# Will this change to a Trainium2 kernel pass its check?

The kernel runs 3 model parts in a row (nemotron, olmoe, olmo) on the 8 cores of one Trainium2 chip. It is written with Tile and Bass and kept as a source tree under src/, which a build step joins into one file. The check builds it, runs it in the instruction-level simulator with the race detector on, and compares the outputs with a reference. The source before the change passes.

## The change

~~~diff
--- a/src/common/stream.py
+++ b/src/common/stream.py
@@ -2,7 +2,7 @@
 from dataclasses import dataclass
 from src.common.arena import USABLE
 from src.common.types import BF16, BYTES, P
-RING = 8
+RING = 6
 PIECE = 2**19
 class Weights:
     def __init__(self, name, step, runs, run):
--- a/src/nemotron/plan.py
+++ b/src/nemotron/plan.py
@@ -67,8 +67,8 @@
     s, ins = p.stream, p.ins
     up = ins["nemotron_w_up"][:, :].rearrange("(j p) n -> p j n", p=P)
     for k in range(0, c.CH, UP_STEP):
-        s.load(f"n_wup{k // UP_STEP}", up[:, k : k + UP_STEP, :], (P, UP_STEP, c.FF), run=384)
+        s.load(f"n_wup{k // UP_STEP}", up[:, k : k + UP_STEP, :], (P, UP_STEP, c.FF))
     down = ins["nemotron_w_down"][:, :].rearrange("(j p) n -> p j n", p=P)
     for k in DOWN_ORDER:
-        s.load(f"n_wdn{k}", down[:, 3 * k : 3 * k + 3], (P, 3, c.D), run=512)
+        s.load(f"n_wdn{k}", down[:, 3 * k : 3 * k + 3], (P, 3, c.D), run=1024)
 
--- a/src/olmo/plan.py
+++ b/src/olmo/plan.py
@@ -52,8 +52,8 @@
     for n in ("gate", "up"):
         w = ins[f"olmo_w_{n}"][:, :].rearrange("(j p) n -> p j n", p=P)
         for k in range(4):
-            s.load(f"o_{n}{k}", w[:, 4 * k : 4 * k + 4], (P, 4, c.FF), run=512)
+            s.load(f"o_{n}{k}", w[:, 4 * k : 4 * k + 4], (P, 4, c.FF))
     w = ins["olmo_w_down"][:, :].rearrange("(j p) n -> p j n", p=P)
     for k in range(4):
-        s.load(f"o_down{k}", w[:, 2 * k : 2 * k + 2], (P, 2, c.D), run=512)
+        s.load(f"o_down{k}", w[:, 2 * k : 2 * k + 2], (P, 2, c.D), run=1024)
 
~~~

## Review

The diff lowers RING from 8 to 6 and changes the run argument of four s.load calls in src/common/stream.py, src/nemotron/plan.py and src/olmo/plan.py. How does src/common/stream.py use RING, PIECE and run, and which semaphores, slots or queues depend on them?

~~~text
$ cat -n src/common/stream.py | sed -n '1,80p'
1	from collections import deque
2	from dataclasses import dataclass
3	from src.common.arena import USABLE
4	from src.common.types import BF16, BYTES, P
5	RING = 8
6	PIECE = 2**19
7	class Weights:
8	    def __init__(self, name, step, runs, run):
9	        self.name, self.step, self.runs, self.run, self.tiles, self.bytes = name, step, runs, run, [], []
10	    def __call__(self, j, at, n=P):
11	        r, d = divmod(at, self.run)
12	        assert d + n <= self.run
13	        i = j // self.step * self.runs + r
14	        assert i < len(self.tiles), f"chunk {j} of {self.name} is not loaded"
15	        return self.tiles[i][:, j % self.step, d : d + n]
16	@dataclass
17	class Piece:
18	    weights: Weights
19	    src: object
20	    shape: tuple
21	class Stream:
22	    def __init__(self, tc, arena):
23	        self.tc, self.nc, self.arena = tc, tc.nc, arena
24	        self.waiting, self.live = deque(), {}
25	        self.ring = deque(tc.alloc_semaphore(f"stream{i}") for i in range(RING))
26	    def load(self, name, src, shape, run=None):
27	        run = run or shape[2]
28	        step = shape[1] if src is None else min(shape[1], max(1, PIECE // (run * BYTES[BF16] * P)))
29	        w = self.live[name] = Weights(name, step, shape[2] // run, run)
30	        for a in range(0, shape[1], step):
31	            b = min(a + step, shape[1])
32	            for r in range(0, shape[2], run):
33	                self.waiting.append(Piece(w, None if src is None else src[:, a:b, r : r + run], (P, b - a, run)))
34	    def pump(self):
35	        while self.waiting:
36	            w, shape = self.waiting[0].weights, self.waiting[0].shape
37	            n = shape[1] * shape[2] * BYTES[BF16]
38	            lo = self.arena.bytes.take(n, self.arena.floor, USABLE)
39	            if lo is None:
40	                return
41	            w.bytes.append((lo, lo + n))
42	            w.tiles.append(self.arena.raw(shape, BF16, lo, f"{w.name}_{len(w.tiles)}"))
43	            src = self.waiting.popleft().src
44	            if src is not None:
45	                sem = self.ring[0]
46	                self.ring.rotate(-1)
47	                with self.tc.tile_critical(name="load", done={(sem, 16): [w.tiles[-1]]}):
48	                    self.nc.sync.dma_start(out=w.tiles[-1][:], in_=src).then_inc(sem, 16)
49	    def done(self, *names):
50	        for name in names:
51	            for lo, hi in self.live.pop(name).bytes:
52	                self.arena.bytes.give(lo, hi)
53	        self.pump()
54	    def __getitem__(self, name):
55	        return self.live[name]
~~~

Stream.pump (lines 43-48) uses the RING semaphores in rotation, each load adding 16 and naming only its own tile in done. Line 28 turns run into a chunk step, and line 32 makes one piece per run. Hazards: two loads in flight on one semaphore; larger pieces failing to find arena room at lines 38-40; reads crossing a piece at line 12. Which places read these weights, set dimensions, or release them?

~~~text
$ grep -rnE 'wup|wdn|o_gate|o_up|o_down|stream|Stream|"o_|DOWN_ORDER|UP_STEP|FF =|FF:|\bD =|CH =|RING|USABLE|\.pump\(' src
src/nemotron/config.py:4:D = 3072
src/nemotron/config.py:5:CH = D // 128
src/nemotron/config.py:10:FF = 9216 // 8
src/nemotron/plan.py:57:UP_STEP = 3
src/nemotron/plan.py:58:DOWN_ORDER = (2, 0, 1)
src/nemotron/plan.py:60:    s, ins = p.stream, p.ins
src/nemotron/plan.py:67:    s, ins = p.stream, p.ins
src/nemotron/plan.py:69:    for k in range(0, c.CH, UP_STEP):
src/nemotron/plan.py:70:        s.load(f"n_wup{k // UP_STEP}", up[:, k : k + UP_STEP, :], (P, UP_STEP, c.FF), run=384)
src/nemotron/plan.py:72:    for k in DOWN_ORDER:
src/nemotron/plan.py:73:        s.load(f"n_wdn{k}", down[:, 3 * k : 3 * k + 3], (P, 3, c.D), run=512)
src/nemotron/ffn.py:5:from src.nemotron.plan import DOWN_ORDER, UP_STEP
src/nemotron/ffn.py:16:def stream_of(p, lane):
src/nemotron/ffn.py:19:    nc, a, n, x = p.nc, p.arena, lane.n, stream_of(p, lane)
src/nemotron/ffn.py:22:    weights = [p.stream[f"n_wup{k}"] for k in range(c.CH // UP_STEP)]
src/nemotron/ffn.py:23:    steps = [(lambda f, j=j: weights[j // UP_STEP](j % UP_STEP, P * f), x[:, j]) for j in range(c.CH)]
src/nemotron/ffn.py:27:        for turn, k in enumerate(DOWN_ORDER):
src/nemotron/ffn.py:39:    nc, x, w = p.nc, stream_of(p, lane), p.stream
src/nemotron/ffn.py:44:            matmul.chain(nc, ps[:, d], ((w[f"n_wup{j // UP_STEP}"](j % UP_STEP, at), x[:, j]) for j in range(c.CH)))
src/nemotron/ffn.py:71:    weights, part = [p.stream[f"n_wdn{k}"] for k in range(3)], a[lane("n_part")]
src/nemotron/ffn.py:74:    groups = [([step(3 * g + d) for d in range(3)], [hid[g], *weights[g].tiles]) for g in DOWN_ORDER]
src/nemotron/ffn.py:80:    nc, a, w = p.nc, p.arena, p.stream
src/nemotron/ffn.py:86:            matmul.chain(nc, ps[:, i], ((w[f"n_wdn{k // 3}"](k % 3, at), a[lane(f"n_hid{k // 3}")][:, k % 3]) for k in range(c.FT)))
src/nemotron/ffn.py:93:    names = [f"n_wup{k}" for k in range(c.CH // UP_STEP)] if what == "up" else [f"n_wdn{k}" for k in range(3)]
src/nemotron/ffn.py:94:    p.stream.done(*names)
src/nemotron/out_proj.py:5:    nc, a, w, n = p.nc, p.arena, p.stream, lane.n
src/nemotron/qkv.py:6:    w, k, d = p.stream, j // STEP, j % STEP
src/nemotron/qkv.py:37:    p.stream.done(*(f"n_w{n}{k}" for k in range(PARTS) for n in "qkv"))
src/schedule.py:9:from src.common.stream import Stream
src/schedule.py:63:    p.stream.pump()
src/schedule.py:114:    p.stream.done("n_wo")
src/schedule.py:131:    p.stream.done("e_wq", "e_wk", "e_wv")
src/schedule.py:147:    p.stream.done("e_wo")
src/schedule.py:150:    p.exchange.open("e_recvA", "x2A", "x2B", "o_stall", "o_mixall", "o_yall", "o_recv", "o_ffall")
src/schedule.py:154:    p.stream.done(*(f"e_down{e}" for e in range(4)))
src/schedule.py:175:    p = Program(tc, nc, ins, outs, arena, Stream(tc, arena), Filler(), gains, Exchange(tc, arena), Engines(tc))
src/common/arena.py:3:USABLE = 207 * 1024
src/common/arena.py:50:        self.bytes, self.floor, self.peak = Bytes(USABLE), 0, 0
src/common/stream.py:3:from src.common.arena import USABLE
src/common/stream.py:5:RING = 8
(171 lines in all)
~~~

From ffn.py lines 23, 44, 71 to 74 and 86: which column ranges are read from each weight, and does any read assume pieces of 512 or 384 columns?

~~~text
$ cat -n src/nemotron/ffn.py | sed -n '14,93p'
14	    s.wait("act", "dve", s.signal("dve", nc.vector.tensor_scalar(m[:, 2], m[:, 2], 0.0, None, ALU.max)))
15	    s.wait("dve", "act", s.signal("act", norms.rsqrt(p, m[:, 1], m[:, 2], 1.0, c.EPS, s)))
16	def stream_of(p, lane):
17	    return p.arena[lane("n_ugall")][:].rearrange("p r (i t) -> p (r i) t", i=c.TILES)
18	def up_fast(p, lane, banks, stat_bank):
19	    nc, a, n, x = p.nc, p.arena, lane.n, stream_of(p, lane)
20	    tiles = [a.psum(bank, (P, 3, lane.wide), F32, "up") for bank in banks]
21	    ps = a.psum(stat_bank, (P, 2, n), F32, "sums")
22	    weights = [p.stream[f"n_wup{k}"] for k in range(c.CH // UP_STEP)]
23	    steps = [(lambda f, j=j: weights[j // UP_STEP](j % UP_STEP, P * f), x[:, j]) for j in range(c.CH)]
24	    gw, temps = a["n_gw"], [a[lane(f"n_t{k}")] for k in range(2)]
25	    with Pipeline(p, "up") as s:
26	        full = s.grow(nc, tiles, steps, between=lambda j: statistics(p, lane, ps, s) if j == c.CH // 2 else None)
27	        for turn, k in enumerate(DOWN_ORDER):
28	            s.wait("dve", "pe", full[k])
29	            s.after("dve", nc.vector.tensor_copy(gw[:, 3 * k : 3 * k + 3], tiles[k][:, :, n:]))
30	            hidden(p, lane, tiles[k], 3 * k, turn, s)
31	            s.uses("act", a[lane(f"n_hid{k}")])
32	            s.uses("dve", tiles[k])
33	        s.uses("pe", a[lane("n_ugall")], a[lane("n_stall")], a["ones32"], *(t for w in weights for t in w.tiles))
34	        s.uses("dve", a[lane("n_mr")], gw, *temps)
35	        s.uses("act", a[lane("n_mr")], a[c.EPS], gw, *temps)
36	    a.release(lane("n_ugall"), lane("n_ug"), lane("n_st"), lane("n_stall"))
37	    release_temps(p, lane)
38	def up_slow(p, lane, banks, stat_bank):
39	    nc, x, w = p.nc, stream_of(p, lane), p.stream
40	    for turn, f0 in enumerate(range(0, c.FT, 3)):
41	        ps = p.arena.psum(banks[turn % len(banks)], (P, 3, lane.n), F32, "up")
42	        for d in range(3):
43	            at = P * (f0 + d)
44	            matmul.chain(nc, ps[:, d], ((w[f"n_wup{j // UP_STEP}"](j % UP_STEP, at), x[:, j]) for j in range(c.CH)))
45	        if turn == 0:
46	            statistics(p, lane, p.arena.psum(stat_bank, (P, 2, lane.n), F32, "sums"))
47	        hidden(p, lane, ps, f0, turn)
48	        yield
49	    release_temps(p, lane)
50	    p.arena.release(lane("n_ugall"), lane("n_ug"), lane("n_st"), lane("n_stall"), "n_gw")
51	def hidden(p, lane, ps, f0, turn, s=PLAIN):
52	    nc, a, n = p.nc, p.arena, lane.n
53	    mean, rstd, gw = a[lane("n_mr")][:, 0], a[lane("n_mr")][:, 1], a["n_gw"]
54	    t = a[lane(f"n_t{turn % 2}")]
55	    if turn >= 2:
56	        s.wait("dve", "act", s.marks[turn - 2])
57	    for d in range(3):
58	        ins = nc.vector.scalar_tensor_tensor(t[:, d], mean, gw[:, f0 + d, 0:1], ps[:, d, :n], ALU.mult, ALU.subtract, reverse1=True)
59	    s.after("dve", ins)
60	    s.wait("act", "dve", s.signal("dve", nc.vector.tensor_tensor(t[:], t[:], rstd.unsqueeze(1).to_broadcast((P, 3, n)), ALU.mult)))
61	    for d in range(3):
62	        ins = nc.scalar.activation(t[:, d], t[:, d], ACT.Relu, bias=gw[:, f0 + d, 1:2])
63	    s.after("act", ins)
64	    s.mark(turn, s.signal("act", nc.scalar.activation(a[lane(f"n_hid{f0 // 3}")][:], t[:], ACT.Square)))
65	def release_temps(p, lane):
66	    p.arena.release(lane("n_t0"), lane("n_t1"), lane("n_mr"))
67	def down_fast(p, lane, banks):
68	    a = p.arena
69	    n = 8 * c.TILES // len(banks)
70	    tiles = [a.psum(bank, (P, n, lane.n), F32, "down") for bank in banks]
71	    weights, part = [p.stream[f"n_wdn{k}"] for k in range(3)], a[lane("n_part")]
72	    hid = [a[lane(f"n_hid{k}")] for k in range(3)]
73	    step = lambda k: (lambda i: weights[k // 3](k % 3, P * i), hid[k // 3][:, k % 3])
74	    groups = [([step(3 * g + d) for d in range(3)], [hid[g], *weights[g].tiles]) for g in DOWN_ORDER]
75	    view = part[:].rearrange("p s (i t) -> p (s i) t", i=c.TILES)
76	    partial_sums(p, "down", tiles, groups, part, view)
77	    a.release(*(lane(f"n_hid{k}") for k in range(3)))
78	    send(p, lane)
79	def down_slow(p, lane, banks):
80	    nc, a, w = p.nc, p.arena, p.stream
81	    part = a[lane("n_part")][:].rearrange("p s (i t) -> p s i t", i=c.TILES)
82	    for s in range(8):
83	        ps = a.psum(banks[s % len(banks)], (P, c.TILES, lane.n), F32, "down")
84	        for i in range(c.TILES):
85	            at = P * (s * c.TILES + i)
86	            matmul.chain(nc, ps[:, i], ((w[f"n_wdn{k // 3}"](k % 3, at), a[lane(f"n_hid{k // 3}")][:, k % 3]) for k in range(c.FT)))
87	        yield
88	        matmul.copy_out(nc, s, part[:, s], ps[:])
89	    a.release(*(lane(f"n_hid{k}") for k in range(3)))
90	def send(p, lane):
91	    p.exchange.send(lane("n_recv"), p.arena[lane("n_part")][:], exchange.SCATTER)
92	def release(p, what):
93	    names = [f"n_wup{k}" for k in range(c.CH // UP_STEP)] if what == "up" else [f"n_wdn{k}" for k in range(3)]
~~~

The previous grep did not show the olmo readers of the tiles o_gate, o_up and o_down loaded in the diff of src/olmo/plan.py. Which lines of src/olmo read streamed weights, call done or set dimensions?

~~~text
$ grep -rnE 'stream|gate|up\b|down|FF|FT|^[A-Z]+ =|tiles|weights' src/olmo
src/olmo/config.py:1:B = 48
src/olmo/config.py:2:D = 2048
src/olmo/config.py:3:CH = D // 128
src/olmo/config.py:4:HEADS = 2
src/olmo/config.py:5:HD = 128
src/olmo/config.py:6:PAIRS = HEADS * B
src/olmo/config.py:7:PAST = 256
src/olmo/config.py:8:COLS = D // 8
src/olmo/config.py:9:TILES = COLS // 128
src/olmo/config.py:10:FF = 8192 // 8
src/olmo/config.py:11:FT = FF // 128
src/olmo/config.py:12:EPS = "eps6"
src/olmo/config.py:13:SCALE = 0.088388348
src/olmo/config.py:14:GROUP = 8
src/olmo/config.py:15:ALL = ("core_a", "core_b", "hbm")
src/olmo/config.py:16:GAINS = [("olmo_g_qn", COLS), ("olmo_g_kn", COLS), ("olmo_g_a2", D), ("olmo_g_m2", D)]
src/olmo/config.py:17:SPEC = {
src/olmo/config.py:26:    "olmo_w_gate": (None, ALL),
src/olmo/config.py:27:    "olmo_w_up": (None, ALL),
src/olmo/config.py:28:    "olmo_w_down": (ALL, None),
src/olmo/plan.py:4:BUFS = [
src/olmo/plan.py:29:    Buf("o_g", (P, c.FT, c.B), F32),
src/olmo/plan.py:30:    Buf("o_hid", (P, c.FT, c.B), BF16),
src/olmo/plan.py:42:    p.stream.load(f"o_{what}{g}", src, (P, c.GROUP * c.HEADS, 2 * P))
src/olmo/plan.py:44:    p.stream.load("o_kT", None, (P, c.PAIRS, 2 * P))
src/olmo/plan.py:48:        p.stream.load(f"o_w{n}", w, (P, c.CH, c.COLS))
src/olmo/plan.py:50:    s, ins = p.stream, p.ins
src/olmo/plan.py:52:    for n in ("gate", "up"):
src/olmo/plan.py:55:            s.load(f"o_{n}{k}", w[:, 4 * k : 4 * k + 4], (P, 4, c.FF), run=512)
src/olmo/plan.py:56:    w = ins["olmo_w_down"][:, :].rearrange("(j p) n -> p j n", p=P)
src/olmo/plan.py:58:        s.load(f"o_down{k}", w[:, 2 * k : 2 * k + 2], (P, 2, c.D), run=512)
src/olmo/attention.py:9:    ps, kT = a.psum(3, (P, 2, c.PAIRS), F32, "sT"), p.stream["o_kT"]
src/olmo/attention.py:15:    p.stream.done("o_kT")
src/olmo/attention.py:52:    nc, a, w = p.nc, p.arena, p.stream
src/olmo/ffn.py:2:from src.common.pipeline import grow_by_group, partial_sums
src/olmo/ffn.py:5:def up(p, banks):
src/olmo/ffn.py:6:    nc, a, w, x, g, hid = p.nc, p.arena, p.stream, p.arena["o_x16"], p.arena["o_g"], p.arena["o_hid"]
src/olmo/ffn.py:7:    sums = [a.psum(bank, (P, c.FT, c.B), F32, "gate_up") for bank in banks]
src/olmo/ffn.py:8:    for name, ps in zip(("gate", "up"), sums):
src/olmo/ffn.py:9:        weights = [w[f"o_{name}{k}"] for k in range(4)]
(57 lines in all)
~~~

The FFN of src/nemotron/ffn.py reads P-wide slices at multiples of P through Weights.__call__, and lines 33 and 74 pass the whole tiles list, so no 384 or 512 boundary is assumed there. olmo FF is 1024 and D is 2048, and src/olmo/ffn.py imports grow_by_group and partial_sums. Do the olmo readers group tiles by column piece?

~~~text
$ cat -n src/olmo/ffn.py | sed -n '1,50p'
1	from src.common import exchange
2	from src.common.pipeline import grow_by_group, partial_sums
3	from src.common.types import ACT, ALU, F32, P
4	from src.olmo import config as c
5	def up(p, banks):
6	    nc, a, w, x, g, hid = p.nc, p.arena, p.stream, p.arena["o_x16"], p.arena["o_g"], p.arena["o_hid"]
7	    sums = [a.psum(bank, (P, c.FT, c.B), F32, "gate_up") for bank in banks]
8	    for name, ps in zip(("gate", "up"), sums):
9	        weights = [w[f"o_{name}{k}"] for k in range(4)]
10	        step = lambda j, weights=weights: (lambda f: weights[j // 4](j % 4, P * f), x[:, j])
11	        groups = [([step(4 * k + d) for d in range(4)], [x, *weights[k].tiles]) for k in range(4)]
12	        for s, full in grow_by_group(p, "ffn_up", [ps], groups):
13	            if name == "gate":
14	                s.wait("act", "pe", full[0])
15	                s.signal("act", nc.scalar.activation(g[:], ps[:], ACT.Silu))
16	                s.uses("act", ps, g)
17	            else:
18	                s.wait("dve", "pe", full[0])
19	                s.signal("dve", nc.vector.tensor_tensor(hid[:], ps[:], g[:], ALU.mult))
20	                s.uses("dve", ps, g, hid)
21	        w.done(*(f"o_{name}{k}" for k in range(4)))
22	    a.release("o_x16", "o_g")
23	def down(p, banks):
24	    a, w = p.arena, p.stream
25	    tiles = [a.psum(bank, (P, c.CH // len(banks), c.B), F32, "down") for bank in banks]
26	    weights, hid, out = [w[f"o_down{k}"] for k in range(4)], a["o_hid"], a["o_part"]
27	    step = lambda j: (lambda i: weights[j // 2](j % 2, P * i), hid[:, j])
28	    groups = [([step(2 * k + d) for d in range(2)], [hid, *weights[k].tiles]) for k in range(4)]
29	    partial_sums(p, "ffn_down", tiles, groups, out, out[:].rearrange("p s (i b) -> p (s i) b", i=c.TILES))
30	    w.done(*(f"o_down{k}" for k in range(4)))
31	    p.exchange.send("o_recv", out[:], exchange.SCATTER)
~~~

The olmo readers hand weight tiles to helpers imported from src/common/pipeline.py, named in the previous grep. How do grow, grow_by_group, partial_sums and uses wait for the loads, and can a wait for one load be met by another load on the same ring semaphore?

~~~text
$ cat -n src/common/pipeline.py | sed -n '1,80p'
1	from src.common.types import ACT
2	class Engines:
3	    def __init__(self, tc):
4	        nc = tc.nc
5	        self.of = {name: tc.alloc_semaphore("pipe_" + name) for name in ("pe", "dve", "act")}
6	        self.queue = {"pe": nc.tensor, "dve": nc.vector, "act": nc.scalar}
7	class Pipeline:
8	    def __init__(self, p, name):
9	        self.tc, self.engines, self.name = p.tc, p.engines, name
10	    def __enter__(self):
11	        self.done, self.count, self.marks = {}, dict.fromkeys(self.engines.of, 0), {}
12	        self.guard = self.tc.tile_critical(name=self.name, done=self.done)
13	        self.guard.__enter__()
14	        return self
15	    def __exit__(self, *args):
16	        return self.guard.__exit__(*args)
17	    def signal(self, engine, ins):
18	        ins.then_inc(self.engines.of[engine], 1)
19	        self.count[engine] += 1
20	        return self.count[engine]
21	    def wait(self, engine, on, count):
22	        self.engines.queue[engine].wait_ge(self.engines.of[on], count)
23	    def after(self, engine, ins):
24	        self.wait(engine, engine, self.signal(engine, ins))
25	    def mark(self, key, count):
26	        self.marks[key] = count
27	    def uses(self, engine, *tiles, count=None):
28	        key = (self.engines.of[engine], count or self.count[engine])
29	        self.done.setdefault(key, []).extend(tiles)
30	    def chain(self, nc, out, pairs):
31	        pairs = list(pairs)
32	        for i, (lhsT, rhs) in enumerate(pairs):
33	            ins = nc.tensor.matmul(out, lhsT, rhs, start=i == 0, stop=i == len(pairs) - 1)
34	        return self.signal("pe", ins)
35	    def grow(self, nc, tiles, steps, first=True, last=True, between=lambda k: None):
36	        for k, (lhsT, rhs) in enumerate(steps):
37	            counts, at, end = [], 0, k == len(steps) - 1
38	            for t in tiles:
39	                for i in range(t.shape[1]):
40	                    out, start = t[:, i, : rhs.shape[1]], first and k == 0 and i == 0
41	                    ins = nc.tensor.matmul(out, lhsT(at), rhs, start=start, stop=last and end, skip_group_check=True)
42	                    at += 1
43	                if end:
44	                    counts.append(self.signal("pe", ins))
45	            between(k)
46	        return counts
47	class Plain:
48	    def __getattr__(self, name):
49	        return (lambda *args, **kwargs: None) if name != "marks" else {0: None, 1: None}
50	PLAIN = Plain()
51	def grow_by_group(p, name, tiles, groups):
52	    for k, (steps, sources) in enumerate(groups):
53	        last = k == len(groups) - 1
54	        with Pipeline(p, name) as s:
55	            counts = s.grow(p.nc, tiles, steps, k == 0, last)
56	            s.uses("pe", *sources)
57	            if last:
58	                yield s, counts
59	            else:
60	                s.uses("pe", *tiles)
61	def partial_sums(p, name, tiles, groups, whole, part):
62	    nc, at = p.nc, 0
63	    for s, full in grow_by_group(p, name, tiles, groups):
64	        for b, t in enumerate(tiles):
65	            engine, out = ("dve", "act")[b % 2], part[:, at : at + t.shape[1]]
66	            at += t.shape[1]
67	            s.wait(engine, "pe", full[b])
68	            ins = nc.vector.tensor_copy(out, t[:]) if engine == "dve" else nc.scalar.activation(out, t[:], ACT.Copy)
69	            s.signal(engine, ins)
70	            s.uses(engine, t, whole)
~~~

Stream.pump at line 47 of src/common/stream.py declares done={(sem, 16): [w.tiles[-1]]}. How does the Tile library treat the done argument of tile_critical, in particular a second critical section on a semaphore whose earlier increment may be outstanding?

~~~text
$ grep -rnE 'tile_critical|done\b.*sem|\(sem, ?(n|16|count|value)' lib/concourse
(library or docs, not printed)
~~~

The olmo readers pass the whole tiles list of a weight (src/olmo/ffn.py lines 11 and 28), so a piece boundary decides no use. With o_down at run 1024, d + n stays within 1024. The grep pointed to tile_critical in tile_rust.pyi, line 849. What does it say of done counts, and of two sections sharing a semaphore?

~~~text
$ cat -n lib/concourse/tile_rust.pyi | sed -n '846,925p'
(library or docs, not printed)
~~~

Line 38 of src/common/stream.py places stream pieces by arena.bytes.take, and the first grep showed src/common/arena.py making bytes from Bytes(USABLE). How does it choose an offset, and what happens when another buffer finds no room because larger pieces moved the free ranges?

~~~text
$ cat -n src/common/arena.py | sed -n '1,80p'
1	from dataclasses import dataclass
2	from src.common.types import BANK, BYTES
3	USABLE = 207 * 1024
4	@dataclass(frozen=True)
5	class Buf:
6	    name: str
7	    shape: tuple
8	    dtype: object
9	    @property
10	    def nbytes(self):
11	        n = BYTES[self.dtype]
12	        for d in self.shape[1:]:
13	            n *= d
14	        return -(-n // 32) * 32
15	class Bytes:
16	    def __init__(self, size):
17	        self.free, self.clock = [(0, size, 0)], 0
18	    def take(self, n, lo, hi, tight=False):
19	        holes = []
20	        for a, b, t in self.free:
21	            a, b = max(a, lo), min(b, hi)
22	            if a < b and holes and holes[-1][-1][1] == a:
23	                holes[-1].append((a, b, t))
24	            elif a < b:
25	                holes.append([(a, b, t)])
26	        best = None
27	        for hole in holes:
28	            size = hole[-1][1] - hole[0][0]
29	            for i, (start, _, _) in enumerate(hole):
30	                if hole[-1][1] < start + n:
31	                    break
32	                since = max(t for a, _, t in hole[i:] if a < start + n)
33	                rank = (size, since) if tight else (since,)
34	                if best is None or rank < best[0]:
35	                    best = (rank, start)
36	        if best is None:
37	            return None
38	        a0, b0 = best[1], best[1] + n
39	        self.free = sorted(x for a, b, t in self.free for x in ((a, min(b, a0), t), (max(a, b0), b, t)) if x[0] < x[1])
40	        return a0
41	    def give(self, lo, hi):
42	        self.clock += 1
43	        self.free = sorted([*self.free, (lo, hi, self.clock)])
44	class Arena:
45	    def __init__(self, tc, stack, bufs):
46	        self.bufs = {b.name: b for b in bufs}
47	        assert len(self.bufs) == len(bufs), "two buffers of one name"
48	        self.pool = stack.enter_context(tc.sbuf_pool(name="arena", bufs=1))
49	        self.banks = stack.enter_context(tc.psum_pool(name="banks", bufs=1))
50	        self.bytes, self.floor, self.peak = Bytes(USABLE), 0, 0
51	        self.tiles, self.at, self.gone, self.count = {}, {}, set(), 0
52	    def __getitem__(self, name):
53	        if name not in self.tiles:
54	            assert name not in self.gone, f"{name} was given back"
55	            b = self.bufs[name]
56	            at = self.bytes.take(b.nbytes, 0, self.floor, tight=True)
57	            assert at is not None, f"no room for {name} ({b.nbytes} bytes) below {self.floor}; {self.largest()}"
58	            self.at[name], self.peak = at, max(self.peak, at + b.nbytes)
59	            self.tiles[name] = self.raw(b.shape, b.dtype, at, name)
60	        return self.tiles[name]
61	    def largest(self):
62	        return sorted(((self.bufs[n].nbytes, n) for n in self.at), reverse=True)[:14]
63	    def release(self, *names):
64	        for name in names:
65	            del self.tiles[name]
66	            at = self.at.pop(name)
67	            self.bytes.give(at, at + self.bufs[name].nbytes)
68	            self.gone.add(name)
69	    def raw(self, shape, dtype, offset, name):
70	        return self.pool.tile(list(shape), dtype, name=name, offset=offset)
71	    def psum(self, bank, shape, dtype, name="ps"):
72	        assert 0 <= bank < 8
73	        self.count += 1
74	        return self.banks.tile(list(shape), dtype, name=f"{name}_{self.count}", offset=bank * BANK)
~~~

The first grep showed src/schedule.py calling pump at line 63 and done at lines 114 to 154. In what order are the weights queued?

~~~text
$ cat -n src/schedule.py | sed -n '30,109p'
30	from src.olmoe import config as e_config
31	from src.olmoe.config import ALL_TOKENS as E
32	from src.olmoe import experts
33	from src.olmoe import handover as e_handover
34	from src.olmoe import out_proj as e_out
35	from src.olmoe import plan as e_plan
36	from src.olmoe import prenorm as e_prenorm
37	from src.olmoe import qkv as e_qkv
38	FLOOR = {"nemotron": 54 * 1024, "olmoe": 54 * 1024, "olmo": 32 * 1024}
39	def loads(p):
40	    n_plan.attention_loads(p)
41	    n_plan.ffn_loads(p)
42	    e_plan.attention_loads(p)
43	    for e in range(4):
44	        e_plan.up_loads(p, e)
45	    for e in range(4):
46	        e_plan.down_loads(p, e)
47	    o_plan.turned_keys(p)
48	    for g in range(cache.GROUPS):
49	        o_plan.cache_load(p, "k", g)
50	    o_plan.qkv_loads(p)
51	    for g in range(cache.GROUPS):
52	        o_plan.cache_load(p, "v", g)
53	    o_plan.rest_loads(p)
54	def run_some(units, n):
55	    for _ in range(n):
56	        next(units, None)
57	def run_all(units):
58	    for _ in units:
59	        pass
60	LN_EXP = "natural_log_exp_and_others"
61	def nemotron(p):
62	    n_prenorm.load(p)
63	    p.stream.pump()
64	    p.exchange.open("n_mixallA", "n_ugallA", "n_stallA", "n_mixallB")
65	    consts.build(p.nc, p.arena)
66	    n_prenorm.load_late(p)
67	    p.gains.load(p)
68	    e_prenorm.load(p)
69	    constants.load(p)
70	    warm.run(p, 26, 7)
71	    n_prenorm.normalize_top(p)
72	    n_prenorm.gains(p, 3)
73	    turn = n_prenorm.turn(p, NA, (4, 5, 6))
74	    outs_a, qkv_a = n_qkv.tiles(p, NA, (0, 1))
75	    multiply = n_qkv.multiply(p, NA, outs_a)
76	    run_some(turn, 2)
77	    for _ in range(2):
78	        run_some(multiply, n_prenorm.PER)
79	        run_some(turn, 1)
80	    run_all(turn)
81	    n_prenorm.sums_low(p)
82	    n_prenorm.normalize_low(p)
83	    n_prenorm.tables(p, 7)
84	    run_all(multiply)
85	    n_qkv.evacuate(p, NA, qkv_a, 3)
86	    n_qkv.rotate(p, NA, (3,))
87	    n_attention.scores(p, 0, (4,))
88	    n_attention.weights(p, 0)
89	    warm.run(p, 6, 7)
90	    n_attention.mix(p, NA, 0, (5, 6))
91	    n_attention.send(p, NA)
92	    run_all(n_prenorm.turn(p, NB, (4, 5, 6)))
93	    outs_b, qkv_b = n_qkv.tiles(p, NB, (2,))
94	    run_all(n_qkv.multiply(p, NB, outs_b))
95	    n_qkv.release(p)
96	    n_prenorm.own_slice(p, (0, 7))
97	    p.gains.build(p, 7)
98	    n_prenorm.gains_behind(p)
99	    n_qkv.evacuate(p, NB, qkv_b, 3)
100	    n_qkv.rotate(p, NB, (3,))
101	    n_out.run(p, NA, (0, 1, 2), 3)
102	    n_attention.scores(p, 1, (4, 5))
103	    n_attention.weights(p, 1)
104	    e_prenorm.constants(p, (7, 3))
105	    constants.run(p, 7)
106	    warm.run(p, 6, 7)
107	    n_attention.mix(p, NB, 1, (4, 5, 6))
108	    n_attention.send(p, NB)
109	    warm.run(p, 6, 7)
~~~

The stub shows only the signature of tile_critical at line 849, not its rules. Bytes.take returns None for a stream piece that finds no room above floor, and Stream.pump then leaves it queued in order; arena buffers are placed below floor. Which rules do the docs state for done, and for a later section that increments the same semaphore before readers of the first have waited?

~~~text
$ grep -rnE 'done=|\bdone\b.*(section|semaphore|count|clear)|(section|semaphore).*(clear|reset|reuse|again).*section|same semaphore' docs
(library or docs, not printed)
~~~

The grep pointed to docs/trainium-docs/programming-models/02-tile.md, lines 118 to 175, and showed that counts run from the entry of a section, so sections may share a semaphore. When two sections increment a shared semaphore, does Tile order them or must the kernel do so, and does the change from 8 to 6 matter?

~~~text
$ cat -n docs/trainium-docs/programming-models/02-tile.md | sed -n '133,182p'
(library or docs, not printed)
~~~

02-tile.md answers that, for a semaphore listed in done=, an increment that does not come from another core waits for the full count of the previous section on it, and code after the section whose work depends on how the body used a listed tile waits for the value listed with that tile. Six semaphores can therefore reduce overlap, but the order stays. What stays open is the placement of the reshaped pieces, since the whole sequence of take and give was not followed. Does the changed kernel pass the check?

## Verdict

1. The change cuts the load semaphores from 8 to 6 and reshapes pieces. By stream.py:28-33, n_wup pieces go from (P,3,384) to (P,1,1152), both 2304 bytes per partition; n_wdn from six of 3072 to three of 4096 and three of 2048; gate and up from (P,4,512) to (P,2,1024), both 4096; o_down from 2048 to 4096.
2. Semaphore race: each load lists (sem, 16) and its tile (stream.py:47). Tile counts from section entry and makes an increment wait for the previous section's count (02-tile.md:147, 157). This held with 8 and holds with 6. Closed.
3. Deadlock: through its semaphore, load k waits for the completion of the earlier DMA there, not for that tile's readers, so the ring adds no wait on later work. A cycle is unlikely.
4. Wrong values: Weights.__call__ (stream.py:10-15) uses the same step, runs and run as load. The readers ask for P columns at multiples of P (nemotron/ffn.py:23, 43-44, 73, 86; olmo/ffn.py:10, 27), and 1024 and 1152 are multiples of 128. Closed.
5. Lost release: uses lists all tiles of each weight (nemotron/ffn.py:33, 74; olmo/ffn.py:11, 28). Closed.
6. Memory, the largest risk: take (arena.py:18-40) needs one contiguous hole, and a late piece would trip the assertion at stream.py:14. Totals per weight are unchanged, but the take and give sequence was not worked through. Open, weighed as unlikely to fire.

Forecast: passes.

## The check

~~~text
tile_stack_nemotron_olmoe_olmo.py: 43 modules, 1678 lines
Relative error of output 0 in the simulator: 5.199e-03
Relative error of output 1 in the simulator: 5.935e-03
Relative error of output 2 in the simulator: 7.795e-03
1 passed
~~~

## What the pass rests on

The check passed, so the placement left open did not fail. Piece order is a candidate: the changed n_wdn has three runs and two chunk steps (3072 / 1024 columns; step 2 over 3 chunks), so stream.py line 13 relies on the loop order at lines 30 and 32. Which other load lines of src pass a run of their own?

~~~text
$ grep -rnE '\.load\(|run=|run =' src
src/nemotron/plan.py:64:            s.load(f"n_w{n}{k}", w[:, 2 * k : 2 * k + 2], (P, 2, 2 * cols), run=2 * cols)
src/nemotron/plan.py:65:    s.load("n_wo", ins["nemotron_w_o"][:, :].rearrange("(j p) n -> p j n", p=P), (P, c.CH, c.COLS))
src/nemotron/plan.py:70:        s.load(f"n_wup{k // UP_STEP}", up[:, k : k + UP_STEP, :], (P, UP_STEP, c.FF))
src/nemotron/plan.py:73:        s.load(f"n_wdn{k}", down[:, 3 * k : 3 * k + 3], (P, 3, c.D), run=1024)
src/nemotron/prenorm.py:17:    rope.load(p, ins["nemotron_cos"], ins["nemotron_sin"], c.T, c.ROPE_HALF, a["n_rope"][:])
src/schedule.py:62:    n_prenorm.load(p)
src/schedule.py:67:    p.gains.load(p)
src/schedule.py:68:    e_prenorm.load(p)
src/schedule.py:69:    constants.load(p)
src/common/stream.py:26:    def load(self, name, src, shape, run=None):
src/common/stream.py:27:        run = run or shape[2]
src/olmoe/plan.py:55:        p.stream.load(f"e_w{n}", w, (P, c.CH, c.COLS))
src/olmoe/plan.py:59:        p.stream.load(f"e_{n}{e}", w, (P, c.CH, c.FF))
src/olmoe/plan.py:62:    p.stream.load(f"e_down{e}", w, (P, c.FT, c.D), run=1024)
src/olmoe/prenorm.py:7:    rope.load(p, ins["olmoe_cos"], ins["olmoe_sin"], c.T, c.HALF, a["e_rope"][:])
src/olmo/plan.py:42:    p.stream.load(f"o_{what}{g}", src, (P, c.GROUP * c.HEADS, 2 * P))
src/olmo/plan.py:44:    p.stream.load("o_kT", None, (P, c.PAIRS, 2 * P))
src/olmo/plan.py:48:        p.stream.load(f"o_w{n}", w, (P, c.CH, c.COLS))
src/olmo/plan.py:51:    s.load("o_wo", ins["olmo_w_o"][:, :].rearrange("(j p) n -> p j n", p=P), (P, c.CH, c.COLS))
src/olmo/plan.py:55:            s.load(f"o_{n}{k}", w[:, 4 * k : 4 * k + 4], (P, 4, c.FF))
src/olmo/plan.py:58:        s.load(f"o_down{k}", w[:, 2 * k : 2 * k + 2], (P, 2, c.D), run=1024)
~~~

With the two loops exchanged, a read of chunk 1 can meet a one-chunk n_wdn piece of shape (P,1,1024). Does the library reject an integer index past the size of a tile's axis when the kernel is traced?

~~~text
$ grep -rnE 'out of (range|bounds)|index.*(exceed|beyond|too large)|IndexError' lib/concourse/bass.py
(library or docs, not printed)
~~~

The first grep showed that n_wdn, e_down, n_w{n}{k} and o_down pass their own run. The second, in lib/concourse/bass.py, pointed to lines 1924, 2012 and 2023 on skipped runtime checks, which do not speak of constant indices. Where does the library define indexing of an access pattern, and does it state a check of an integer index?

~~~text
$ grep -rnE 'def __getitem__|[Ii]nteger index|index .*out of' lib/concourse
(library or docs, not printed)
~~~

The grep pointed to ap.pyi line 92 and tensor_handle.pyi line 42, which are stubs, so whether a constant index is checked stays unsettled. The patch exchanges only the two loops of Stream.load that order the pieces; the slices, shapes and semaphores stay. Does the kernel depend on that order, and does it stop at the build or give wrong numbers?

The change gives n_wdn three column runs and two chunk steps, so Weights.__call__ (stream.py:13) finds the right piece only if load queues all runs of the first step before the second. With the loops exchanged, index 1 is the piece of chunk 2, columns 0 to 1023, with shape (P,1,1024), where the reader expects chunks 0 and 1, columns 1024 to 2047. Chunk 1 then has no place in that tile, so an index check should stop the trace; without a check, the matmuls would read wrong weights.

~~~diff
--- a/src/common/stream.py
+++ b/src/common/stream.py
@@ -27,9 +27,9 @@
         run = run or shape[2]
         step = shape[1] if src is None else min(shape[1], max(1, PIECE // (run * BYTES[BF16] * P)))
         w = self.live[name] = Weights(name, step, shape[2] // run, run)
-        for a in range(0, shape[1], step):
-            b = min(a + step, shape[1])
-            for r in range(0, shape[2], run):
+        for r in range(0, shape[2], run):
+            for a in range(0, shape[1], step):
+                b = min(a + step, shape[1])
                 self.waiting.append(Piece(w, None if src is None else src[:, a:b, r : r + run], (P, b - a, run)))
     def pump(self):
         while self.waiting:
~~~

Likely refused: tracing the nemotron down projection indexes chunk 1 of a one-chunk n_wdn tile, and the build stops with an index or bounds error before any core runs.

~~~text
tile_stack_nemotron_olmoe_olmo.py: 43 modules, 1678 lines
src/main.py:10: in tile_stack_nemotron_olmoe_olmo_kernel
src/schedule.py:183: in schedule__run
src/schedule.py:112: in schedule__nemotron
src/nemotron/ffn.py:76: in nemotron_ffn__down_fast
src/common/pipeline.py:63: in common_pipeline__partial_sums
src/common/pipeline.py:55: in common_pipeline__grow_by_group
src/common/pipeline.py:41: in grow
src/nemotron/ffn.py:73: in <lambda>
src/common/stream.py:15: in __call__
E   IndexError: index 1 for dimension 1 is out of range [0, 1) for [128, 1, 1024]. Note bass does not support negative indexing.
1 failed
~~~

## Why

The changed kernel passed. In src/common/stream.py, load queues every column run of one chunk step before the next step, and line 13 computes the tile index in that order. The changed n_wdn has two chunk steps and three runs of 1024 columns, so its reads find the right pieces only in that order. With the two loops of load exchanged, the build stopped at line 15, called from down_fast, with an IndexError: index 1 for dimension 1 of [128, 1, 1024]. That run bears out the piece order for n_wdn. No run isolates the move from 8 to 6 stream semaphores or the placement of the reshaped pieces. To carry away: in the versions that passed, load queued pieces in the order that line 13 indexes, and the version with its loops exchanged failed at the build.

Read before the verdict: src/common/stream.py:1-80, src/nemotron/ffn.py:14-93, src/olmo/ffn.py:1-50, src/common/pipeline.py:1-80, lib/concourse/tile_rust.pyi:846-925, src/common/arena.py:1-80, src/schedule.py:30-109, docs/trainium-docs/programming-models/02-tile.md:133-182.
